# Will this change to a Trainium2 kernel pass its check?

The kernel runs 3 model parts in a row (qwen306, citri, f5) on the 8 cores of one Trainium2 chip. It is written with Tile and Bass and kept as a source tree under src/, which a build step joins into one file. The check builds it, runs it in the instruction-level simulator with the race detector on, and compares the outputs with a reference. The source before the change passes.

## The change

~~~diff
--- a/src/common/exchange.py
+++ b/src/common/exchange.py
@@ -1,3 +1,5 @@
+from concourse import mybir
+from concourse.replica_groups import CoreAddress, get_dma_mask_from_physical, logical_to_physical_core_id
 ALL = [list(range(8))]
 def all_to_all(k, pairs, pattern):
     with k.tc.collective(replica_groups=ALL, shared_outs=[out for out, _ in pairs], sems=1) as cc:
@@ -7,4 +9,17 @@
     with k.tc.collective(replica_groups=ALL, shared_outs=[out], sems=1) as cc:
         inc = cc.remote_dma_broadcast_einops(out, src, remote_sem=cc.sems[0], repeat=pattern)
         cc.wait_inc(cc.sems[0], inc, acquire=[out])
+def to_zero(k, out, src):
+    with k.tc.collective(replica_groups=ALL, shared_outs=[out], sems=1, stream="out") as cc:
+        for arm in k.tc.SwitchCoreId([mybir.EngineType.Pool]):
+            rank = arm.logical % 8
+            me, zero = arm.pa.phys, logical_to_physical_core_id(arm.logical - rank, arm.node_id_4)
+            if rank:
+                mask = get_dma_mask_from_physical(me, zero)
+                to = CoreAddress.from_physical(zero)
+                cc.remote_dma(out[:, rank], src, remote_sem=cc.sems[0], pid=to.pnc, routing_id=to.rid, dma_engine_mask=mask)
+            else:
+                got = sum(get_dma_mask_from_physical(logical_to_physical_core_id(arm.logical + r, arm.node_id_4), zero).bit_count() for r in range(1, 8))
+                cc.wait_entry_barrier(synchronizes=[out])
+                cc.wait_inc(cc.sems[0], got, acquire=[out])
 
--- a/src/qwen306/mlp.py
+++ b/src/qwen306/mlp.py
@@ -1,6 +1,6 @@
 from concourse import mybir
 from src.citri.mix import diagonals
-from src.common.exchange import all_gather
+from src.common.exchange import to_zero
 from src.common.order import Section
 from src.qwen306.config import GROUPS, HT, KT
 ALU, ACT = mybir.AluOpType, mybir.ActivationFunctionType
@@ -59,7 +59,8 @@
         s.ends_at(out, q["y0n"], ar.psum[3])
 def send_out(k):
     nc, q, out = k.nc, k.q, k.outs[0]
-    all_gather(k, q["y0all"][:], q["y0n"][:], "R p f -> S p R f")
+    to_zero(k, q["y0all"][:], q["y0n"][:])
+    nc.sync.dma_start(out=q["y0all"][:, 0], in_=q["y0n"][:])
     nc.sync.dma_start(out=out[384:896, :].rearrange("(r t) d -> t r d", t=64), in_=q["y0all"][0:64])
     for j, tile in enumerate((7, 0, 1, 2)):
         nc.sync.dma_start(out=out[128 * tile : 128 * tile + 128, :].rearrange("(r t) d -> t r d", t=16), in_=q["y0all"][64 + 16 * j : 80 + 16 * j])
~~~

## Review

The diff replaces all_gather in send_out with to_zero, which sends from seven ranks to rank zero, plus a local copy into q["y0all"][:, 0]. This look reads src/qwen306/mlp.py around the hunk: who writes q["y0n"], what order does Section give it, and what follows send_out?

~~~text
$ cat -n src/qwen306/mlp.py | sed -n '1,75p'
1	from concourse import mybir
2	from src.citri.mix import diagonals
3	from src.common.exchange import all_gather
4	from src.common.order import Section
5	from src.qwen306.config import GROUPS, HT, KT
6	ALU, ACT = mybir.AluOpType, mybir.ActivationFunctionType
7	def mlp(k):
8	    nc, q, c, ar = k.nc, k.q, k.consts, k.arena
9	    flat = lambda ap: ap.rearrange("p k n -> p (k n)")
10	    with Section(k, "qwen_mlp") as s:
11	        silu, hid = [], []
12	        for j in range(GROUPS):
13	            marks = []
14	            for w, pair in (("gate", 0), ("up", 1)):
15	                item, loaded = k.stream.use(s, f"{w}{j}")
16	                wt = item.t[:].rearrange("p (k n) -> p k n", k=KT)
17	                s.pe.need(loaded, hid[j - 2] if j > 1 else None, silu[j - 2] if j > 1 else None)
18	                bank = ar.bank(2 * pair + j % 2)
19	                for h in range(4):
20	                    for kk in range(KT):
21	                        m = nc.tensor.matmul(bank[:, 128 * h : 128 * h + 128], wt[:, kk, 128 * h : 128 * h + 128], q["h2T"][:, kk, :], start=kk == 0, stop=kk == KT - 1)
22	                marks.append(s.pe(m))
23	                k.stream.free(s, f"{w}{j}", marks[-1])
24	            s.act.need(marks[0], hid[j - 2] if j > 1 else None)
25	            silu.append(s.act(nc.scalar.activation(q["sil"][:, j % 2, :], ar.bank(j % 2), ACT.Silu)))
26	            s.dve.need(marks[1], silu[j])
27	            hid.append(s.dve(nc.vector.tensor_tensor(out=flat(q["hidT"][:, 4 * j : 4 * j + 4, :]), in0=ar.bank(2 + j % 2), in1=q["sil"][:, j % 2, :], op=ALU.mult)))
28	            if j == 0:
29	                k.stream.pump(s, "down5")
30	                diagonals(k, s)
31	        item = [k.stream.use(s, f"down{j}") for j in range(GROUPS)]
32	        y, turned = [], None
33	        s.pe.need(hid[-1])
34	        for m8 in range(KT):
35	            bank = ar.bank(4 + m8 // 4)[:, 128 * (m8 % 4) : 128 * (m8 % 4) + 128]
36	            for kk in range(HT):
37	                s.pe.need(item[kk // 4][1])
38	                w = item[kk // 4][0].t[:].rearrange("p (k n) -> p k n", k=4)[:, kk % 4, 128 * m8 : 128 * m8 + 128]
39	                m = nc.tensor.matmul(bank, w, q["hidT"][:, kk, :], start=kk == 0, stop=kk == HT - 1)
40	            if m8 % 4 == 3:
41	                b = m8 // 4
42	                last = s.pe(m)
43	                s.dve.need(last)
44	                part = lambda name: flat(q[name][:, 4 * b : 4 * b + 4, :])
45	                y.append(s.dve(nc.vector.tensor_tensor(out=part("y0T"), in0=ar.bank(4 + b), in1=part("x2T"), op=ALU.add)))
46	        for kk in range(KT):
47	            s.pe.need(y[kk // 4])
48	            m = nc.tensor.transpose(ar.bank16(6)[:, 128 * kk : 128 * kk + 128], q["y0T"][:, kk, :], c.ident[:])
49	        turned = s.pe(m)
50	        s.act.need(turned)
51	        out = s.act(nc.scalar.copy(q["y0n"][:], ar.bank16(6)))
52	        for j in range(GROUPS):
53	            k.stream.free(s, f"down{j}", last)
54	        s.ends_at(marks[1], q["h2T"])
55	        s.ends_at(last, q["hidT"])
56	        s.ends_at(turned, q["y0T"], c.ident)
57	        s.ends_at(hid[-1], q["sil"], ar.psum[0], ar.psum[1])
58	        s.ends_at(y[1], q["x2T"], ar.psum[2])
59	        s.ends_at(out, q["y0n"], ar.psum[3])
60	def send_out(k):
61	    nc, q, out = k.nc, k.q, k.outs[0]
62	    all_gather(k, q["y0all"][:], q["y0n"][:], "R p f -> S p R f")
63	    nc.sync.dma_start(out=out[384:896, :].rearrange("(r t) d -> t r d", t=64), in_=q["y0all"][0:64])
64	    for j, tile in enumerate((7, 0, 1, 2)):
65	        nc.sync.dma_start(out=out[128 * tile : 128 * tile + 128, :].rearrange("(r t) d -> t r d", t=16), in_=q["y0all"][64 + 16 * j : 80 + 16 * j])
~~~

Lines 51 and 59 of src/qwen306/mlp.py show that s.act writes q["y0n"] and that Section ends it there; nothing follows send_out in that file. From the names in the hunk: where are y0all and y0n placed, where is send_out called, and which collectives, core switches and barriers does src use?

~~~text
$ grep -rnE 'y0all|y0n|send_out|all_gather|all_to_all|collective\(|SwitchCoreId|barrier|stream=|remote_dma' src
src/citri/mix.py:2:from src.common.exchange import all_gather
src/citri/mix.py:104:    all_gather(k, t["parts"][:], t["part"][:], "R p f -> S p R f")
src/citri/gate.py:2:from src.common.exchange import all_gather
src/citri/gate.py:56:    all_gather(k, t["y1all"][0:88], t["y1n"][0:88, :], "R p f -> S p R f")
src/citri/halo.py:2:from src.common.exchange import all_gather
src/citri/halo.py:15:    all_gather(k, t["eA"][:, 1:17, :].rearrange("p (a r) x -> p a r x", a=2), t["eS"][:], "R p a x -> S p a R x")
src/main.py:2:from src.common.exchange import all_to_all
src/main.py:10:from src.f5.mlp import mlp as f5_mlp, send_out as f5_send_out
src/main.py:14:from src.qwen306.mlp import mlp, send_out
src/main.py:38:        all_to_all(k, [(k.q["mixA"][:, h].rearrange("p r h t -> p r (h t)"), k.q["mixS"][:, h].rearrange("p s h t -> p s (h t)")) for h in range(2)], "R p S f -> S p R f")
src/main.py:44:        send_out(k)
src/main.py:54:        f5_send_out(k)
src/qwen306/mlp.py:3:from src.common.exchange import all_gather
src/qwen306/mlp.py:51:        out = s.act(nc.scalar.copy(q["y0n"][:], ar.bank16(6)))
src/qwen306/mlp.py:59:        s.ends_at(out, q["y0n"], ar.psum[3])
src/qwen306/mlp.py:60:def send_out(k):
src/qwen306/mlp.py:62:    all_gather(k, q["y0all"][:], q["y0n"][:], "R p f -> S p R f")
src/qwen306/mlp.py:63:    nc.sync.dma_start(out=out[384:896, :].rearrange("(r t) d -> t r d", t=64), in_=q["y0all"][0:64])
src/qwen306/mlp.py:65:        nc.sync.dma_start(out=out[128 * tile : 128 * tile + 128, :].rearrange("(r t) d -> t r d", t=16), in_=q["y0all"][64 + 16 * j : 80 + 16 * j])
src/qwen306/plan.py:33:    "y0n": (33280, [P, 1024], BF16),
src/qwen306/plan.py:34:    "y0all": (36864, [P, 8, 1024], BF16),
src/common/exchange.py:2:def all_to_all(k, pairs, pattern):
src/common/exchange.py:3:    with k.tc.collective(replica_groups=ALL, shared_outs=[out for out, _ in pairs], sems=1) as cc:
src/common/exchange.py:4:        inc = sum(cc.remote_dma_broadcast_einops(out, src, remote_sem=cc.sems[0], rearrange=pattern) for out, src in pairs)
src/common/exchange.py:6:def all_gather(k, out, src, pattern):
src/common/exchange.py:7:    with k.tc.collective(replica_groups=ALL, shared_outs=[out], sems=1) as cc:
src/common/exchange.py:8:        inc = cc.remote_dma_broadcast_einops(out, src, remote_sem=cc.sems[0], repeat=pattern)
src/f5/mlp.py:2:from src.common.exchange import all_gather
src/f5/mlp.py:67:def send_out(k):
src/f5/mlp.py:69:    all_gather(k, f["y2all"][:], f["y2n"][:], "R p f -> S p R f")
src/f5/setup.py:2:from src.common.exchange import all_gather
src/f5/setup.py:56:    all_gather(k, f["mod"][:].rearrange("p (r f) -> p r f", r=8), f["modS"][:], "R p f -> S p R f")
src/f5/attention.py:2:from src.common.exchange import all_gather, all_to_all
src/f5/attention.py:19:    all_gather(k, f["hA"][:].rearrange("p r k t -> p r (k t)"), f["hS"][:].rearrange("p k t -> p (k t)"), "R p f -> S p R f")
src/f5/attention.py:93:    all_to_all(k, [(f["mA"][:], f["mS"][:])], "R p S t -> S p R t")
~~~

y0n starts at 33280 and y0all at 36864 in src/qwen306/plan.py, while y0n has 1024 BF16 values per partition, that is 2048 bytes; send_out is called at src/main.py line 44. This look reads plan.py, found through those names: which other tiles overlap the 16384 bytes of y0all from 36864?

~~~text
$ cat -n src/qwen306/plan.py | sed -n '1,60p'
1	from src.common.arena import BF16, F32, P
2	from src.qwen306.config import GROUPS
3	TABLE = {
4	    **{f"xin{i}": (2048 * i, [P, 1024], BF16) for i in range(8)},
5	    "xT": (16384, [P, 2, 8, 128], BF16),
6	    "ropeA": (20480, [P, 8, 2, 128], BF16),
7	    "ropeB": (24576, [P, 8, 2, 128], BF16),
8	    "cos": (32768, [P, 8, 64], BF16),
9	    "sin": (33792, [P, 8, 64], BF16),
10	    "gain": (35840, [P, 256], BF16),
11	    "qk": (36864, [P, 2, 384], BF16),
12	    "t1": (38400, [P, 2, 384], BF16),
13	    "t2": (39936, [P, 2, 384], BF16),
14	    "rop": (41472, [P, 2, 384], BF16),
15	    "junkx": (43008, [P, 1024], BF16),
16	    "junk": (28672, [P, 2, 384], BF16),
17	    "stat": (45056, [P, 128], F32),
18	    "qkT": (45568, [P, 3, 1024], BF16),
19	    "V": (51712, [P, 8, 128], BF16),
20	    "prob": (0, [P, 2, 2, 1024], BF16),
21	    "probT": (8192, [P, 2, 2048], BF16),
22	    "mixS": (53760, [P, 2, 8, 2, 64], BF16),
23	    "mixA": (57856, [P, 2, 8, 2, 64], BF16),
24	    "xo": (61952, [P, 1024], BF16),
25	    "xoT": (64000, [P, 8, 128], BF16),
26	    "x2T": (0, [P, 8, 128], F32),
27	    "sqT": (16384, [P, 8, 128], BF16),
28	    "h2T": (18432, [P, 8, 128], BF16),
29	    "hidT": (20480, [P, 24, 128], BF16),
30	    "sil": (26624, [P, 2, 512], F32),
31	    "rb": (30720, [P, 128], F32),
32	    "y0T": (31232, [P, 8, 128], BF16),
33	    "y0n": (33280, [P, 1024], BF16),
34	    "y0all": (36864, [P, 8, 1024], BF16),
35	}
36	def loads(ins):
37	    def cut(a, b, k):
38	        return lambda t: t[:].rearrange("p (k n) -> p k n", k=k)[:, :, a:b]
39	    def rows(w):
40	        return w.rearrange("(k p) n -> p k n", p=P)
41	    out = [("wqkv", [(cut(0, 256, 8), rows(ins["qwen306_w_q"])), (cut(256, 384, 8), rows(ins["qwen306_w_k"])), (cut(384, 512, 8), rows(ins["qwen306_w_v"]))])]
42	    for j in range(4):
43	        out.append((f"wo{j}", [(cut(0, 1024, 4), rows(ins["qwen306_w_o"][512 * j : 512 * (j + 1), :]))]))
44	    for j in range(GROUPS):
45	        for w in ("gate", "up"):
46	            out.append((f"{w}{j}", [(cut(0, 512, 8), rows(ins[f"qwen306_w_{w}"][:, 512 * j : 512 * (j + 1)]))]))
47	    for j in range(GROUPS):
48	        out.append((f"down{j}", [(cut(0, 1024, 4), rows(ins["qwen306_w_down"][512 * j : 512 * (j + 1), :]))]))
49	    return out
~~~

The grep places send_out at src/main.py line 44 and f5_send_out at line 54. This look reads src/main.py: which stages run before and after line 44?

~~~text
$ cat -n src/main.py | sed -n '1,75p'
1	from contextlib import ExitStack
2	from src.common.exchange import all_to_all
3	from src.common.kit import Kit
4	from src.citri import plan as cplan
5	from src.citri.gate import gate, turn_out
6	from src.citri.halo import edges
7	from src.citri.mix import mix
8	from src.f5 import plan as fplan
9	from src.f5.attention import attention as f5_attention, enter as f5_enter
10	from src.f5.mlp import mlp as f5_mlp, send_out as f5_send_out
11	from src.f5.setup import modulation
12	from src.qwen306 import plan as qplan
13	from src.qwen306.attention import attention
14	from src.qwen306.mlp import mlp, send_out
15	from src.qwen306.oproj import oproj, own_x
16	from src.qwen306.qkv import qkv
17	from src.qwen306.start import start, vectors
18	EIGHT = ("core_a", "core_b", "hbm")
19	def input_shard_spec():
20	    spec = {f"qwen306_w_{n}": (None, EIGHT) for n in "qkv"}
21	    spec |= {f"f5_w_{n}": (None, EIGHT) for n in ("q", "k", "v", "mod")}
22	    return spec | {f"f5_b_{n}": (EIGHT,) for n in ("q", "k", "v", "mod")}
23	def tile_stack_qwen306_citri_f5_kernel(tc, ins, outs):
24	    with ExitStack() as stack:
25	        k = Kit(tc, ins, outs, stack)
26	        k.q = k.arena.plan(qplan.TABLE, "q")
27	        k.t = k.arena.plan(cplan.TABLE, "c")
28	        k.stream.plan(qplan.loads(ins))
29	        k.stream.plan(cplan.loads(ins))
30	        k.f = k.arena.plan(fplan.TABLE, "f")
31	        k.stream.plan(fplan.loads(ins))
32	        start(k)
33	        qkv(k)
34	        own_x(k)
35	        k.stream.fill("up5")
36	        vectors(k)
37	        attention(k)
38	        all_to_all(k, [(k.q["mixA"][:, h].rearrange("p r h t -> p r (h t)"), k.q["mixS"][:, h].rearrange("p s h t -> p s (h t)")) for h in range(2)], "R p S f -> S p R f")
39	        oproj(k)
40	        k.stream.fill("down3")
41	        mlp(k)
42	        k.stream.fill("fwo0")
43	        edges(k)
44	        send_out(k)
45	        mix(k, 0)
46	        gate(k, 0)
47	        mix(k, 1)
48	        modulation(k)
49	        gate(k, 1)
50	        f5_enter(k)
51	        turn_out(k)
52	        f5_attention(k)
53	        f5_mlp(k)
54	        f5_send_out(k)
~~~

src/qwen306/plan.py gives y0all bytes 36864 to 53248, over V, qkT, stat and others; src/main.py gives no core branch around send_out, so the output copies at mlp.py lines 63 to 65 run on every core. From the calls in to_zero: where do the libraries define collective, wait_entry_barrier, remote_dma and the handling of shared_outs?

~~~text
$ grep -rnE 'def collective|def wait_entry_barrier|def remote_dma|def wait_inc|shared_outs|def SwitchCoreId|entry_barrier|class Collective' lib/concourse
(library or docs, not printed)
~~~

The look at src/main.py showed send_out between edges and mix without a core branch, so ranks one to seven also copy y0all to their output. From the tiles that plan.py lays over y0all: which lines in src write or end qkT, V, stat, junkx, rop, t1, t2 and qk before y0all takes that memory?

~~~text
$ grep -rnE 'q\["(qkT|V|stat|junkx|rop|t1|t2|qk)"\]|outs\[0\]|ends_at\(.*q\[' src
src/citri/halo.py:14:        s.ends_at(m, t["eA"], t["eS"], q["y0T"])
src/citri/halo.py:24:    s.ends_at(m, xc, q["y0T"], t["eA"])
src/qwen306/start.py:17:            s.ends_at(xin[i], q[f"xin{i}"])
src/qwen306/start.py:31:        s.ends_at(m, q["gain"], q["cos"], q["sin"], q["ropeA"], q["ropeB"])
src/qwen306/mlp.py:54:        s.ends_at(marks[1], q["h2T"])
src/qwen306/mlp.py:55:        s.ends_at(last, q["hidT"])
src/qwen306/mlp.py:56:        s.ends_at(turned, q["y0T"], c.ident)
src/qwen306/mlp.py:57:        s.ends_at(hid[-1], q["sil"], ar.psum[0], ar.psum[1])
src/qwen306/mlp.py:58:        s.ends_at(y[1], q["x2T"], ar.psum[2])
src/qwen306/mlp.py:59:        s.ends_at(out, q["y0n"], ar.psum[3])
src/qwen306/mlp.py:61:    nc, q, out = k.nc, k.q, k.outs[0]
src/qwen306/attention.py:12:    st = q["stat"]
src/qwen306/attention.py:28:                        m = nc.tensor.matmul(pair[:, c0:c1], q["qkT"][:, h, 128 * i : 128 * i + 128], q["qkT"][:, 2, c0:c1], start=True, stop=not last)
src/qwen306/attention.py:54:                    m = nc.tensor.matmul(acc, q["V"][:, kt, :], q["probT"][:, t % 2, 256 * kt : 256 * kt + 256], start=kt == 0, stop=kt == i)
src/qwen306/attention.py:59:        s.ends_at(turned[7], q["prob"], q["qkT"], c.ident, c.mask)
src/qwen306/attention.py:60:        s.ends_at(mixed[7], q["probT"], q["V"], ar.psum[2])
src/qwen306/attention.py:63:        s.ends_at(out[7], q["mixS"], ar.psum[3])
src/qwen306/qkv.py:25:    st = q["stat"]
src/qwen306/qkv.py:43:                a = s.act(nc.scalar.activation(q["junkx"][:], q[f"xin{i}"][:], ACT.Square, accum_out=ssx[:, i : i + 1]))
src/qwen306/qkv.py:56:                qk = q["qk"][:, i % 2, :]
src/qwen306/qkv.py:61:                ev_q[i] = s.act(nc.scalar.activation(q["V"][:, i, :], acc[:, 384:512], ACT.Identity, scale=rx[:, i : i + 1]))
src/qwen306/qkv.py:75:                    m = nc.tensor.transpose(rt[:, 128 * h : 128 * h + 128], q["rop"][:, i % 2, 128 * h : 128 * h + 128], c.ident[:])
src/qwen306/qkv.py:78:                ev_r[i] = s.dve(nc.vector.tensor_copy(q["qkT"][:, :, 128 * i : 128 * i + 128], rt.rearrange("p (h n) -> p h n", h=3)))
src/qwen306/qkv.py:81:            s.ends_at(roped[i], q[f"xin{i}"])
src/qwen306/qkv.py:82:        s.ends_at(pe_q[7], q["xT"], ar.psum[0])
src/qwen306/qkv.py:83:        s.ends_at(roped[7], *(q[n] for n in ("qk", "ropeA", "ropeB", "t1", "t2", "junk", "junkx", "stat")), c.minus_half)
src/qwen306/qkv.py:84:        s.ends_at(pe_r[7], q["rop"], c.ident)
src/qwen306/qkv.py:85:        s.ends_at(ev_r[7], q["qkT"], ar.psum[2])
src/qwen306/qkv.py:86:        s.ends_at(ev_q[7], q["V"], ar.psum[1])
src/qwen306/oproj.py:50:        s.ends_at(turned, q["xo"], c.ident)
src/qwen306/oproj.py:51:        s.ends_at(heads, q["mixA"])
src/qwen306/oproj.py:52:        s.ends_at(x2[1], q["xoT"], ar.psum[0])
src/qwen306/oproj.py:53:        s.ends_at(mean, q["sqT"], c.ones)
src/qwen306/oproj.py:55:        s.ends_at(h, q["x2T"], q["h2T"], q["rb"], c.cols[0])
~~~

src/qwen306/attention.py lines 59 and 60 end qkT and V; the printed end at qkv.py line 83 names stat, junkx, t1, t2 and qk, and attention.py line 12 takes stat again. The library grep pointed to lib/concourse/tile.py from line 671 to line 974: what do a collective's shared outs, wait_inc and the entry barrier wait do on each core?

~~~text
$ cat -n lib/concourse/tile.py | sed -n '878,957p'
(library or docs, not printed)
~~~

Since ranks one to seven of the diff's send_out copy y0all without receiving remote slices: what do docs say about uninitialized, stale or unwritten SBUF reads and replicated outputs?

~~~text
$ grep -rnE '[Uu]ninit|unwritten|never written|[Ss]tale (read|bytes|data)|outputs? (of|on|from) (every|each|all|core)|replicated output' docs
(library or docs, not printed)
~~~

The earlier library grep pointed to lib/concourse/tile.py, where line 952 begins the broadcast and its text at lines 969 to 974 covers the entry barrier; the lines printed so far show no plain remote_dma. This look reads on: does each remote send wait for the entry barrier?

~~~text
$ cat -n lib/concourse/tile.py | sed -n '1010,1089p'
(library or docs, not printed)
~~~

The docs lines name stale bytes for other cases and do not settle unwritten SBUF reads; tile.py's lines do not show plain remote_dma. Since ranks one to seven read y0all slices nobody writes there: how does the interpreter treat unwritten or foreign SBUF reads?

~~~text
$ grep -rnE '[Uu]ninitiali[sz]ed|uninit_|[Uu]nwritten|[Ss]tale|never.written|[Rr]ead.before.write|no writer|without a writer|def remote_dma\(' lib/concourse/bass_interp.py
(library or docs, not printed)
~~~

bass_interp.py's two lines, 531 and 1122, do not describe reads of unwritten SBUF. Plain remote_dma also stays open. Over the whole library tree: where is an uninitialized or foreign read reported, and where is remote_dma or the once-only entry barrier wait defined?

~~~text
$ grep -rnE '[Uu]ninitiali[sz]ed (read|mem|SBUF|byte|data)|(reads?|reading) (of )?(unwritten|uninit|never.written|another|freed|released)|def remote_dma\(|def _entry_barrier_wait_once|def _touch|unwritten (SBUF|byte|mem)|poison|nan.?fill|fill.*NaN' lib/concourse
(library or docs, not printed)
~~~

The grep pointed to tile.py lines 1108 and 1416 for remote_dma and the barrier wait, and bass_interp.py names 0xFF poison at allocation. From y0all's slice 4, at 36864 + 4 x 2048 = 45056, where stat begins: which stat columns does src write, and how does the arena hand bytes from tile to tile?

~~~text
$ grep -rnE '\bst\[|memset\(|class Arena|def plan|def ends_at|alloc|\.release|\.free\(|tc\.tile|t1 = |q\["t[12]"\]|"t1"|pool\.tile|overlap' src
src/citri/mix.py:93:            k.stream.free(s, f"cup{b}{j}", gelu[j])
src/citri/mix.py:94:            k.stream.free(s, f"cdown{b}{j}", last)
src/citri/gate.py:42:            k.stream.free(s, f"cup{b}{j}", last)
src/citri/halo.py:8:        s.dve(nc.vector.memset(t["eA"][:], 0.0))
src/citri/halo.py:9:        m = s.dve(nc.vector.memset(t["eS"][:], 1.0))
src/qwen306/mlp.py:23:                k.stream.free(s, f"{w}{j}", marks[-1])
src/qwen306/mlp.py:53:            k.stream.free(s, f"down{j}", last)
src/qwen306/plan.py:12:    "t1": (38400, [P, 2, 384], BF16),
src/qwen306/attention.py:13:    rows = RowStats(st[:, 64:128], 16)
src/qwen306/qkv.py:7:    qk, t1, t2, rop = (q[n][:, i % 2, :] for n in ("qk", "t1", "t2", "rop"))
src/qwen306/qkv.py:26:    ssx, ex, rx, eex = (st[:, 8 * i : 8 * i + 8] for i in range(4))
src/qwen306/qkv.py:27:    ssh = st[:, 32:56].rearrange("p (i h) -> p i h", h=3)
src/qwen306/qkv.py:79:        k.stream.free(s, "wqkv", pe_q[7])
src/qwen306/qkv.py:83:        s.ends_at(roped[7], *(q[n] for n in ("qk", "ropeA", "ropeB", "t1", "t2", "junk", "junkx", "stat")), c.minus_half)
src/qwen306/oproj.py:49:            k.stream.free(s, f"wo{j}", heads)
src/common/kit.py:10:        self.sems = {n: tc.alloc_semaphore(f"lane_{n}") for n in LANES}
src/common/kit.py:11:        self.loads = [tc.alloc_semaphore(f"load{i}") for i in range(24)]
src/common/arena.py:9:class Arena:
src/common/arena.py:16:        self.psum = [nc.alloc_psum_tensor(f"pair{i}", [P, 1024], F32) for i in range(4)]
src/common/arena.py:22:        t = self.nc.alloc_sbuf_tensor_at(name, list(shape), dtype, offset=self.base + offset)
src/common/arena.py:25:    def plan(self, table, prefix):
src/common/stream.py:10:        self.sems = [kit.tc.alloc_semaphore(f"ring{i}") for i in range(SLOTS)]
src/common/stream.py:13:    def plan(self, loads):
src/common/order.py:27:        self.guard = self.kit.tc.tile_critical(name=self.name, done=self.done)
src/common/order.py:35:    def ends_at(self, mark, *tensors):
src/common/consts.py:21:        m0 = s.dve(nc.vector.memset(self.ident[:], 0.0))
src/common/consts.py:22:        m1 = s.dve(nc.vector.memset(self.mask[:], 0.0))
src/common/consts.py:23:        one = s.dve(nc.vector.memset(self.ones[:], 2.0**-10))
src/common/consts.py:24:        eps = s.dve(nc.vector.memset(self.eps6[:], 1e-6))
src/common/consts.py:25:        half = s.dve(nc.vector.memset(self.minus_half[:], -0.5))
src/common/consts.py:26:        full = s.dve(nc.vector.memset(self.ones32[:], 1.0))
src/common/consts.py:27:        s.ends_at(s.dve(nc.vector.memset(self.rows[2][:], 0.0)), self.rows[2])
src/f5/mlp.py:23:            k.stream.free(s, f"fwo{j}", last)
src/f5/mlp.py:61:            k.stream.free(s, f"fup{j}", up)
src/f5/mlp.py:62:            k.stream.free(s, f"fdown{j}", last)
src/f5/setup.py:8:    a = s.pool(nc.gpsimd.memset(f["turn"][:], 0.0))
src/f5/setup.py:9:    b = s.pool(nc.gpsimd.memset(f["spread"][:], 0.0))
src/f5/setup.py:54:            k.stream.free(s, f"fmod{j}", last)
src/f5/plan.py:24:    "t1": (59392, [P, 2, 512], BF16),
src/f5/attention.py:37:        a = s.dve(nc.vector.tensor_tensor(out=f["t1"][:, j, :], in0=f["qb"][:, j, :], in1=f["cosT"][:], op=ALU.mult))
(43 lines in all)
~~~

The grep shows stat slices 0:32 and 32:56 in qkv.py lines 26 and 27 and 64:128 in attention.py line 13, so columns 56:64 have no printed slice. It shows arena tensors overlaid at fixed offsets by arena.py line 22, but no ownership rule. Remote_dma's barrier wait and the output comparison remain unread. What does the check report?

## Verdict

1. The change replaces an all_gather that filled y0all on every core. Now only rank 0 receives slices 1 to 7; each core copies y0n into slice 0.
2. The output copies at mlp.py lines 63 to 65 still run without a core branch (main.py line 44), so ranks 1 to 7 read slices that nothing in to_zero delivers to them.
3. plan.py lines 11 to 19 and 34 put y0all over qk, t1, t2, rop, junkx, stat, qkT and V. Printed ends of these tiles are at qkv.py lines 83 to 86 and attention.py lines 59 and 60. Ranks 1 to 7 therefore read other tensors' bytes.
4. Slice 4 starts at 36864 + 4 x 2048 = 45056, where stat starts. The printed stat slices cover columns 0:56 and 64:128. Columns 56:64, at 45056 + 56 x 4 = 45280, are likely never written and hold 0xFF poison.
5. Senders overwriting rank 0 early: the diff makes rank 0 wait for the entry barrier; whether remote_dma waits on the sender is open, since tile.py line 1108 was not read.
6. The semaphore count sums the mask bits of seven senders in the diff; increments per bit and the "out" stream stay open.
7. Step 3 weighs most: the former gather supplied these bytes, and no printed line does now. A bad read is likely; no printed line shows how the simulator checks such reads.

Forecast: bad read.

## The check

~~~text
tile_stack_qwen306_citri_f5.py: 27 modules, 1293 lines
E   concourse.bass_interp.WorkerFailure: Worker process crashed during simulation: 2 (exit code 1), 3 (exit code 1), 4 (exit code 1), 5 (exit code 1), 6 (exit code 1), 7 (exit code 1), 8 (exit code 1)
E   Worker 2 raised RuntimeError: Attempt to read data for sbuf tensor timed_kernel/q_y0all_161 (id: 74) accessed memory that's potentially conflicting with
E     - timed_kernel/q_t1_139 (debug: Some(OpDebugInfo(OpDebugInfoData { op_name: None, tensorizer_id: None, filename: Some("tile_stack_qwen306_citri_f5.py"), lineno: Some(50), bass_funcname: Some("common_arena__Arena.at"), kernel_name: Some("test_tile_stack_qwen306_citri_f5:timed_kernel"), 
E     - timed_kernel/q_t2_140 (debug: Some(OpDebugInfo(OpDebugInfoData { op_name: None, tensorizer_id: None, filename: Some("tile_stack_qwen306_citri_f5.py"), lineno: Some(50), bass_funcname: Some("common_arena__Arena.at"), kernel_name: Some("test_tile_stack_qwen306_citri_f5:timed_kernel"), 
E     - timed_kernel/q_rop_141 (debug: Some(OpDebugInfo(OpDebugInfoData { op_name: None, tensorizer_id: None, filename: Some("tile_stack_qwen306_citri_f5.py"), lineno: Some(50), bass_funcname: Some("common_arena__Arena.at"), kernel_name: Some("test_tile_stack_qwen306_citri_f5:timed_kernel"), 
E     - timed_kernel/q_junkx_142 (debug: Some(OpDebugInfo(OpDebugInfoData { op_name: None, tensorizer_id: None, filename: Some("tile_stack_qwen306_citri_f5.py"), lineno: Some(50), bass_funcname: Some("common_arena__Arena.at"), kernel_name: Some("test_tile_stack_qwen306_citri_f5:timed_kernel"), 
E     - timed_kernel/q_stat_144 (debug: Some(OpDebugInfo(OpDebugInfoData { op_name: None, tensorizer_id: None, filename: Some("tile_stack_qwen306_citri_f5.py"), lineno: Some(50), bass_funcname: Some("common_arena__Arena.at"), kernel_name: Some("test_tile_stack_qwen306_citri_f5:timed_kernel"), 
E     - timed_kernel/q_qkT_145 (debug: Some(OpDebugInfo(OpDebugInfoData { op_name: None, tensorizer_id: None, filename: Some("tile_stack_qwen306_citri_f5.py"), lineno: Some(50), bass_funcname: Some("common_arena__Arena.at"), kernel_name: Some("test_tile_stack_qwen306_citri_f5:timed_kernel"), 
E     - timed_kernel/q_V_146 (debug: Some(OpDebugInfo(OpDebugInfoData { op_name: None, tensorizer_id: None, filename: Some("tile_stack_qwen306_citri_f5.py"), lineno: Some(50), bass_funcname: Some("common_arena__Arena.at"), kernel_name: Some("test_tile_stack_qwen306_citri_f5:timed_kernel"), 
E    [len(self.mem_ids) = 139]
E   caused by RuntimeError: in instruction I-2767: OpDebugInfo(OpDebugInfoData { op_name: None, tensorizer_id: None, filename: Some("tile_stack_qwen306_citri_f5.py"), lineno: Some(896), bass_funcname: Some("qwen306_mlp__send_out"), kernel_name: Some("test_tile_stack_qwen306_citri_f5:timed_kernel"), 
E   (The other workers' errors are in this exception's `raised`, and on stderr.)
1 failed
~~~

## Finding the cause

Workers 2 to 8 raised, worker 2 at the read of q_y0all in send_out, while worker 1, rank 0, is not in that list. From to_zero in the diff, which uses SwitchCoreId with Pool: where do libraries define or use that switch, and with which engines?

~~~text
$ grep -rnE 'SwitchCoreId\(|def SwitchCoreId|SwitchCoreId = |class SwitchCoreId|class .*SwitchCore' lib/concourse
(library or docs, not printed)
~~~

The output gives the failing read in qwen306_mlp__send_out for worker 2, rank 1. If output copies are confined to rank 0, send_out leaves the other cores' output 0 unwritten. From that point: does check.log show which core's outputs are compared?

~~~text
$ grep -rnE 'assert|output|expected|core 0|cores|Worker 1 |replicat|shard|compare|allclose' check.log
2:INFO: coresim phase load the stock activation tables: 0.72s wall, 0.72s cpu in this process
3:INFO: coresim shared blob: 0.06GiB/core x 8 cores = 0.46GiB (poisoned at alloc) less 0.34GiB of inputs used in place; top mems: qwen306_w_up=0.01GiB, qwen306_w_gate=0.01GiB, qwen306_w_down=0.01GiB, qwen306_w_o=0.00GiB, f5_w_up=0.00GiB, f5_w_down=0.00GiB, citri_w_up1=0.00GiB, citri_w_up0=0.00GiB; the run needs 0.2GiB 
4:INFO: coresim phase allocate and poison shared mems (77 mems): 0.03s wall, 0.16s cpu in this process
6:Worker: 1, cores: [0]
7:Worker: 2, cores: [1]
8:Worker: 3, cores: [2]
9:Worker: 4, cores: [3]
10:Worker: 5, cores: [4]
11:Worker: 6, cores: [5]
12:Worker: 7, cores: [6]
13:Worker: 8, cores: [7]
14:INFO: coresim phase fork 8 workers: 0.13s wall, 0.10s cpu in this process
15:INFO: coresim phase copy 0.0 GB of inputs into 8 cores (0.4 GB used in place): 0.01s wall, 0.03s cpu in this process
225:INFO     concourse:_compat.py:1108 coresim phase load the stock activation tables: 0.72s wall, 0.72s cpu in this process
226:INFO     concourse:_compat.py:1108 coresim shared blob: 0.06GiB/core x 8 cores = 0.46GiB (poisoned at alloc) less 0.34GiB of inputs used in place; top mems: qwen306_w_up=0.01GiB, qwen306_w_gate=0.01GiB, qwen306_w_down=0.01GiB, qwen306_w_o=0.00GiB, f5_w_up=0.00GiB, f5_w_down=0.00GiB, citri_w_up1=0.00GiB, citri_w_up0
227:INFO     concourse:_compat.py:1108 coresim phase allocate and poison shared mems (77 mems): 0.03s wall, 0.16s cpu in this process
229:INFO     concourse:_compat.py:1108 coresim phase fork 8 workers: 0.13s wall, 0.10s cpu in this process
230:INFO     concourse:_compat.py:1108 coresim phase copy 0.0 GB of inputs into 8 cores (0.4 GB used in place): 0.01s wall, 0.03s cpu in this process
~~~

check.log line 3 calls the shared memory poisoned at allocation, but its matched lines do not show which core's output is compared. The library grep pointed to tile.py line 2623 for SwitchCoreId, with Pool in most uses. This look reads it: may another engine, such as SP, own an arm with DMA starts?

~~~text
$ cat -n lib/concourse/tile.py | sed -n '2610,2689p'
(library or docs, not printed)
~~~

The failure printed for worker 2 lies in the output copies, and their destination is k.outs[0]. Which other lines in src write k.outs, and do any of them restrict the write to a core or stand as evidence that each core writes its own share?

~~~text
$ grep -rnE 'outs|out=out\[|nc\.sync|rank|core' src
src/citri/gate.py:5:from src.citri.halo import blank_outside
src/citri/gate.py:39:                conv_in = blank_outside(k, s, x1)
src/citri/gate.py:49:    nc, t, c, ar, out = k.nc, k.t, k.consts, k.arena, k.outs[1]
src/citri/gate.py:57:    nc.sync.dma_start(out=out[0:512, :].rearrange("(r t) d -> t r d", t=64), in_=t["y1all"][0:64])
src/citri/gate.py:58:    nc.sync.dma_start(out=out[512:640, :].rearrange("(r t) d -> t r d", t=16), in_=t["y1all"][72:88])
src/citri/halo.py:26:def blank_outside(k, s, ready):
src/main.py:18:EIGHT = ("core_a", "core_b", "hbm")
src/main.py:23:def tile_stack_qwen306_citri_f5_kernel(tc, ins, outs):
src/main.py:25:        k = Kit(tc, ins, outs, stack)
src/qwen306/start.py:12:        item = k.stream.pump(s, "wqkv", (nc.sync, nc.scalar, nc.scalar))
src/qwen306/mlp.py:61:    nc, q, out = k.nc, k.q, k.outs[0]
src/qwen306/mlp.py:63:    nc.sync.dma_start(out=q["y0all"][:, 0], in_=q["y0n"][:])
src/qwen306/mlp.py:64:    nc.sync.dma_start(out=out[384:896, :].rearrange("(r t) d -> t r d", t=64), in_=q["y0all"][0:64])
src/qwen306/mlp.py:66:        nc.sync.dma_start(out=out[128 * tile : 128 * tile + 128, :].rearrange("(r t) d -> t r d", t=16), in_=q["y0all"][64 + 16 * j : 80 + 16 * j])
src/qwen306/oproj.py:8:    pid = nc.sync.partition_id()
src/qwen306/oproj.py:9:    nc.sync.dma_start(out=xo[0:64, :], in_=x[bass.ds(pid * 64 + 384, 64), :])
src/qwen306/oproj.py:11:        nc.sync.dma_start(out=xo[64 + 16 * j : 80 + 16 * j, :], in_=x[bass.ds(pid * 16 + 128 * tile, 16), :])
src/common/kit.py:7:    def __init__(self, tc, ins, outs, stack):
src/common/kit.py:8:        self.tc, self.nc, self.ins, self.outs = tc, tc.nc, ins, outs
src/common/order.py:24:        self.sp = Lane(nc.sync, kit.sems["sp"])
src/common/order.py:32:        (engine or self.kit.nc.sync).dma_start(out=out, in_=in_).then_inc(sem, 16)
src/common/exchange.py:2:from concourse.replica_groups import CoreAddress, get_dma_mask_from_physical, logical_to_physical_core_id
src/common/exchange.py:5:    with k.tc.collective(replica_groups=ALL, shared_outs=[out for out, _ in pairs], sems=1) as cc:
src/common/exchange.py:9:    with k.tc.collective(replica_groups=ALL, shared_outs=[out], sems=1) as cc:
src/common/exchange.py:13:    with k.tc.collective(replica_groups=ALL, shared_outs=[out], sems=1, stream="out") as cc:
src/common/exchange.py:15:            rank = arm.logical % 8
src/common/exchange.py:16:            me, zero = arm.pa.phys, logical_to_physical_core_id(arm.logical - rank, arm.node_id_4)
src/common/exchange.py:17:            if rank:
src/common/exchange.py:20:                cc.remote_dma(out[:, rank], src, remote_sem=cc.sems[0], pid=to.pnc, routing_id=to.rid, dma_engine_mask=mask)
src/common/exchange.py:22:                got = sum(get_dma_mask_from_physical(logical_to_physical_core_id(arm.logical + r, arm.node_id_4), zero).bit_count() for r in range(1, 8))
src/common/softmax.py:6:def exp_rows(k, s, st, u, scores, p, written, p_free):
src/common/softmax.py:9:    m = s.dve(k.nc.vector.tensor_reduce(out=col(st.nm), in_=scores, axis=AX.X, op=ALU.max, negate=True))
src/common/softmax.py:11:    return s.act(k.nc.scalar.activation(p, scores, ACT.Exp, bias=col(st.nm), accum_out=col(st.total)))
src/f5/norm.py:22:        m = s.dve(nc.vector.tensor_scalar(out=out[:, i, :], in0=f["nrm"][:, i % tiles, :], scalar1=f["mod1"][:, 8 * j + i : 8 * j + i + 1], scalar2=f["mod"][:, 8 * shift + i : 8 * shift + i + 1], op0=ALU.mult, op1=ALU.add))
src/f5/mlp.py:68:    f, out = k.f, k.outs[2]
src/f5/mlp.py:70:    k.nc.sync.dma_start(out=out[:, :].rearrange("(r t) d -> t r d", t=64), in_=f["y2all"][:])
~~~

gate.py 57 and f5/mlp.py 70 write other outputs without a core branch, so the compared core stays unshown. The earlier grep placed remote_dma at tile.py 1108: does it carry the entry barrier wait?

~~~text
$ cat -n lib/concourse/tile.py | sed -n '1106,1180p'
(library or docs, not printed)
~~~

The lines of src/ and check.log did not show whose copy of a replicated output is compared with the reference. If copies run on rank 0 alone, send_out leaves the other cores' k.outs[0] unwritten. Which lines in bass2jax.py collect outputs, and do they need each core's copy?

~~~text
$ grep -rnE 'out_specs|check_rep|check_vma|replicated|diverg|first core|core 0|outputs? of|per-core out' lib/concourse/bass2jax.py
(library or docs, not printed)
~~~

tile.py line 1136 gives the send of remote_dma the entry barrier wait if no earlier operation of the collective took it in that basic block; the matched bass2jax.py lines do not show whose output is compared with the reference, so that stays open. The patch puts the local copy and the output copies into SP arms of rank 0. Does the run then pass, including its output comparison?

The message names a read of q_y0all in qwen306_mlp__send_out on core 1 (worker 2) that finds bytes last written through q_t1, q_t2, q_rop, q_junkx, q_stat, q_qkT and q_V; workers 2 to 8 raised. src/qwen306/plan.py lines 11 to 19 place those tensors under y0all (line 34). Before the change all_gather wrote all eight slices on every core. Line 20 of src/common/exchange.py now writes slice rank on rank 0 only, and line 63 of src/qwen306/mlp.py fills slice 0 on each core. Lines 64 and 66 still copy all eight slices on every core, so ranks 1 to 7 read slices 1 to 7 that nothing wrote through y0all there. The replacement of all_gather by to_zero, with unrestricted output copies, set it off.

~~~diff
--- a/src/qwen306/mlp.py
+++ b/src/qwen306/mlp.py
@@ -60,8 +60,10 @@
 def send_out(k):
     nc, q, out = k.nc, k.q, k.outs[0]
     to_zero(k, q["y0all"][:], q["y0n"][:])
-    nc.sync.dma_start(out=q["y0all"][:, 0], in_=q["y0n"][:])
-    nc.sync.dma_start(out=out[384:896, :].rearrange("(r t) d -> t r d", t=64), in_=q["y0all"][0:64])
-    for j, tile in enumerate((7, 0, 1, 2)):
-        nc.sync.dma_start(out=out[128 * tile : 128 * tile + 128, :].rearrange("(r t) d -> t r d", t=16), in_=q["y0all"][64 + 16 * j : 80 + 16 * j])
+    for arm in k.tc.SwitchCoreId([mybir.EngineType.SP]):
+        if arm.logical % 8 == 0:
+            nc.sync.dma_start(out=q["y0all"][:, 0], in_=q["y0n"][:])
+            nc.sync.dma_start(out=out[384:896, :].rearrange("(r t) d -> t r d", t=64), in_=q["y0all"][0:64])
+            for j, tile in enumerate((7, 0, 1, 2)):
+                nc.sync.dma_start(out=out[128 * tile : 128 * tile + 128, :].rearrange("(r t) d -> t r d", t=16), in_=q["y0all"][64 + 16 * j : 80 + 16 * j])
 
~~~

The bad read on ranks 1 to 7 should go away, since those ranks no longer read y0all in send_out, and rank 0 reads eight slices that were written there. The run likely passes; the open risk is that the comparison also takes the output of other cores, which would then likely show wrong values.

~~~text
tile_stack_qwen306_citri_f5.py: 27 modules, 1295 lines
Relative error of output 0 in the simulator: 2.983e-03
Relative error of output 1 in the simulator: 3.465e-03
Relative error of output 2 in the simulator: 4.288e-03
1 passed
~~~

## Why

In the changed kernel, to_zero in src/common/exchange.py sent slices 1 to 7 of q["y0all"] to rank 0, while send_out in src/qwen306/mlp.py filled slice 0 and copied all eight slices out on every core. On ranks 1 to 7 the other seven slices had not been written through y0all. src/qwen306/plan.py lays y0all over t1, t2, rop, junkx, stat, qkT and V, and the failed run names these seven tensors at worker 2's read. With the local copy and the output copies both confined to rank 0, the run passed; it does not separate the effects of those two moves. In these runs, copying all eight y0all slices held where each copying core had received or written all eight, and failed where cores had written only slice 0.

Read before the verdict: src/qwen306/mlp.py:1-75, src/qwen306/plan.py:1-60, src/main.py:1-75, lib/concourse/tile.py:878-957, lib/concourse/tile.py:1010-1089.
